# Will this change to a Trainium2 kernel pass its check?

The kernel runs 3 model parts in a row (ditxl, bertb, codegen350) on the 8 cores of one Trainium2 chip. It is written with Tile and Bass and kept as a source tree under src/, which a build step joins into one file. The check builds it, runs it in the instruction-level simulator with the race detector on, and compares the outputs with a reference. The source before the change passes.

## The change

~~~diff
--- a/src/bertb/config.py
+++ b/src/bertb/config.py
@@ -8,6 +8,6 @@
     return rank if rank < 6 else rank - 6
 B_V, B_O, G_A, B_A, B_DOWN, G_M, B_M, B_Q, B_K = 0, 6, 12, 18, 24, 30, 36, 42, 44
 C_GA, C_BA, C_UP, C_DOWN, ROWS = 46, 54, 62, 66, 74
-BROWS, WQKV, WO = 20, 22, 25
-WUP, WDN = (26, 27, 28, 29), (30, 31, 32, 36)
+BROWS, WQKV, WO = 18, 20, 23
+WUP, WDN = (26, 28, 29, 30), (31, 32, 33, 35)
 
--- a/src/codegen350/config.py
+++ b/src/codegen350/config.py
@@ -5,5 +5,5 @@
 EPS = 1e-5
 PIECE = 24
 GROUP = 8
-KEYS, WO, WQKV, VALUES, WUP, WDN = (35, 37, 33, 34), 38, 39, (42, 43, 44, 45), 46, 47
+KEYS, WO, WQKV, VALUES, WUP, WDN = (27, 34, 24, 25), 39, 36, (42, 43, 44, 45), 40, 41
 
--- a/src/codegen350/plan.py
+++ b/src/codegen350/plan.py
@@ -17,8 +17,9 @@
     return run(
         at,
         ("c_ya", [128, 8, XC, 48], BF, "boproj", "cqkv"), *((f"c_v{i}", CACHE, BF, "boproj", "cattn") for i in range(4)),
-        ("c_wqkv", [128, 3, KC, 128], BF, "boproj", "cqkv"),
     )
+def wqkv(at):
+    return run(at, ("c_wqkv", [128, 3, KC, 128], BF, "bup", "cqkv"))
 def wo(at):
     return run(at, ("c_wo", [128, D], BF, "boproj", "cout"))
 def weights(at):
--- a/src/common/sems.py
+++ b/src/common/sems.py
@@ -1,6 +1,6 @@
 from src.common.stream import NAMES as STREAM
 DITXL = (
-    "rows_m rows_1 rows_d co_pe co_dve md_pe md_act md_dve md_h md_ha x_m1 x_m2 sd_pe sd_dve sd_act x_st ln_nm ln_ev ln_evd ln_tp qk_pe qk_act qk_dve qv_pe qv_act qt_pe qt_act qt_dve own_pe own_dve "
+    "w_q w_v b1_pe b1_dve rows_m rows_1 rows_d co_pe co_dve md_pe md_act md_dve md_h md_ha x_m1 x_m2 sd_pe sd_dve sd_act x_st ln_nm ln_ev ln_evd ln_tp qk_pe qk_act qk_dve qv_pe qv_act qt_pe qt_act qt_dve own_pe own_dve "
     "x_mix0 x_mix1 op_pe op_dve op_act x_h2_00 x_h2_01 x_h2_02 x_h2_10 x_h2_11 x_h2_12 up_pe up_act dn_pe dn_dve "
     "x_ff_00 x_ff_01 x_ff_02 x_ff_10 x_ff_11 x_ff_12 rd_pe rd_dve "
     "ro_pe ro_act x_y0_0 x_y0_1"
@@ -11,5 +11,5 @@
 CODEGEN350 = (
     "rows_c cr_pe cr_dve ck_pe ck_act ck_dve x_hand_c cl_pe cl_dve cl_act cq_pe cq_dve cq_act cs_pe cs_dve cs_act cf_pe cf_act cf_dve x_part x_out"
 ).split()
-NAMES = ["su_pool", "su_fix", "hf_dve", "end", "sent", "sent_ff", "sent0", "own0", "sent1", "own1", "at_pe", "at_max", "at_row", "at_exp", "at_pv", "at_mix", *DITXL, *BERTB, *CODEGEN350, *STREAM]
+NAMES = ["su_pool", "su_fix", "end", "sent", "sent_ff", "sent0", "own0", "sent1", "own1", "at_pe", "at_max", "at_row", "at_exp", "at_pv", "at_mix", *DITXL, *BERTB, *CODEGEN350, *STREAM]
 
--- a/src/ditxl/columns.py
+++ b/src/ditxl/columns.py
@@ -1,6 +1,14 @@
 from src.common.kernel import ALU, BF
 from src.ditxl import config as c
 from src.ditxl.load import ROW_DMAS
+def first_biases(k, bank):
+    t, s = k.t, k.s
+    k.pe.wait_ge(s.rows_1, 16)
+    ps = k.bank(bank, dt=BF)[:, : c.M1]
+    k.pe.transpose(ps, t.d_rows1[:], t.ident[: c.M1, : c.M1]).then_inc(s.b1_pe, 1)
+    k.dve.wait_ge(s.b1_pe, 1)
+    k.dve.tensor_scalar(t.d_b1[:, 9:18], ps[:, 9:18], 1.0, None, ALU.add)
+    k.dve.tensor_copy(t.d_b1[:, 0:9], ps[:, 0:9]).then_inc(s.b1_dve, 1)
 def columns(k, bank):
     t, s = k.t, k.s
     k.pe.wait_ge(s.rows_d, 16 * ROW_DMAS)
--- a/src/ditxl/config.py
+++ b/src/ditxl/config.py
@@ -11,5 +11,5 @@
 AUG = 96
 M1, M2 = 18, 36
 B_MOD, B_O, B_DOWN, B_V, B_UP, B_Q, B_K, ROWS = 0, 36, 45, 54, 63, 68, 70, 72
-XO, WM1, X, WQ, WK, WV, WM2, WO, WUP, WDN, LOADS = 0, 2, 4, 10, 11, 12, 13, 15, 17, 18, 20
+XO, WM1, X, WK, WM2, WO, WUP, WDN, LOADS = 0, 2, 4, 10, 11, 13, 15, 16, 18
 
--- a/src/ditxl/heads.py
+++ b/src/ditxl/heads.py
@@ -1,25 +1,35 @@
 from src.common import attn
 from src.ditxl import config as c
-from src.ditxl import mod, qkv
+from src.ditxl import columns, mod, qkv
 def heads(k):
     t = k.t
     zero = dict(pe=0, max=0, row=0, exp=0, pv=0, mix=0)
     return attn.Heads(c.NT, c.E, c.AUG, c.SCALE, (0, 2, 6), (4, 5), (t.d_qT0, t.d_qT1), (t.d_kT0, t.d_kT1), t.d_vA, t.d_pT, t.d_nmax, t.d_rec, t.d_mix, zero)
 def run(k):
     a, s, pe = heads(k), k.s, k.pe
+    tile = lambda i: (attn.s_tile(k, a, 0, i), attn.maximum(k, a, 0, i))
+    bank = a.o_banks[1]
     qkv.tokens(k)
+    columns.columns(k, 4)
+    columns.second_biases(k)
+    qkv.turn(k, 0)
+    pe.wait_ge(s.co_dve, 1)
     qkv.v(k, 0)
-    qkv.turn(k, 0)
+    pe.wait_ge(s.qt_act, 1)
+    pe.wait_ge(s.qt_dve, 1)
+    tile(0)
+    qkv.turn(k, 1)
     qkv.v(k, 1)
-    qkv.turn(k, 1)
-    pe.wait_ge(s.qt_act, 1)
-    for i in range(c.NT):
-        if i < 3:
-            pe.wait_ge((s.qt_dve, s.qt_act, s.qt_dve)[i], (1, 2, 2)[i])
-        attn.s_tile(k, a, 0, i), attn.maximum(k, a, 0, i)
+    pe.wait_ge(s.qt_act, 2)
+    tile(1)
+    pe.wait_ge(s.qt_dve, 2)
+    tile(2)
     pe.wait_ge(s.qv_act, 2)
-    bank = a.o_banks[1]
-    attn.second_half(k, a, [
-        lambda: mod.second_sums(k, bank, 0, 18), lambda: mod.second_sums(k, bank, 18, 36), lambda: mod.second_rest(k, bank),
-        lambda: None, lambda: mod.second_rows(k, bank)])
+    mod.second_sums(k, bank)
+    tile(3)
+    mod.second_rest(k, bank)
+    tile(4)
+    mod.second_rows(k, bank)
+    tile(5)
+    attn.second_half(k, a)
 
--- a/src/ditxl/ln1.py
+++ b/src/ditxl/ln1.py
@@ -16,9 +16,9 @@
     if j >= 2:
         pe.wait_ge(s.ln_ev, j - 1)
         pe.wait_ge(s.ln_evd, j - 1)
-    slot, xh = k.bank(3 * (j % 2), 3), t.d_xh[:, j % 3, :].rearrange("n (p f) -> n p f", f=c.KC)
+    slot, xh = k.bank(3 * (j % 2), 3), t.d_xh[:, j % 3, :]
     for f in range(c.KC):
-        last = pe.matmul(slot[:, 128 * f : 128 * f + 128], xh[:, :, f], t.ident[:], start=True, stop=True)
+        last = pe.matmul(slot[:, 128 * f : 128 * f + 128], xh[:, 128 * f : 128 * f + 128], t.ident[:], start=True, stop=True)
     last.then_inc(s.ln_tp, 1)
 def empty(k, j):
     t, s, act, dve = k.t, k.s, k.act, k.dve
--- a/src/ditxl/load.py
+++ b/src/ditxl/load.py
@@ -1,11 +1,14 @@
 from src.common.stream import issue, issue_by_rank
 from src.ditxl import config as c
-def early_rows(k):
+def early(k):
     t, act, g = k.t, k.act, lambda n: k.ins["ditxl_" + n]
+    kp = lambda w: w.rearrange("(k p) n -> p k n", p=128)
     act.wait_ge(k.s.su_pool, 1)
     act.dma_start(t.d_cond[0:1, :], g("cond")[:, 0:128]).then_inc(k.s.rows_m, 16)
     act.dma_start(t.d_cond[1:2, :16], g("cond")[:, 128:144]).then_inc(k.s.rows_m, 16)
-    act.dma_start(t.d_bm1[:], g("b_mod")[0 : 2 * c.D].rearrange("(m p k) -> p m k", m=2, k=c.KC)).then_inc(k.s.rows_1, 16)
+    act.dma_start(t.d_rows1[:], g("b_mod")[0 : 2 * c.D].rearrange("(n p) -> n p", p=128)).then_inc(k.s.rows_1, 16)
+    act.dma_start(t.d_wqkv[:, 0], kp(g("w_q"))).then_inc(k.s.w_q, 16)
+    k.pool.dma_start(t.d_wqkv[:, 2], kp(g("w_v"))).then_inc(k.s.w_v, 16)
 def rows(k):
     t, sp, g = k.t, k.sp, lambda n: k.ins["ditxl_" + n]
     sp.wait_ge(k.s.su_pool, 2)
@@ -27,7 +30,7 @@
     issue_by_rank(k, c.XO, 2, lambda r: [(t.d_xo[c.L * h : c.L * (h + 1), :], xr[r, h]) for h in range(2)])
     issue(k, c.WM1, [(t.d_wm1[:], wm[0:128, :one]), (t.d_wm1b[:], wm[128:144, :one])])
     issue(k, c.X, [(t.d_x[:, j, :], x[:, j, :]) for j in range(c.NT)])
-    issue(k, c.WQ, [(t.d_wqkv[:, i], g("w_" + n).rearrange("(p k) n -> p k n", k=c.KC)) for i, n in enumerate("qkv")])
+    issue(k, c.WK, [(t.d_wqkv[:, 1], g("w_k").rearrange("(k p) n -> p k n", p=128))])
 def second(k):
     t, g = k.t, lambda n: k.ins["ditxl_" + n]
     kp = lambda w: w.rearrange("(k p) n -> p k n", p=128)
--- a/src/ditxl/mod.py
+++ b/src/ditxl/mod.py
@@ -1,5 +1,5 @@
 from src.common import exchange
-from src.common.kernel import ACT, ALU, AX, BF
+from src.common.kernel import ACT, ALU, BF
 from src.common.setup import IDENT
 from src.common.stream import RING
 from src.ditxl import config as c
@@ -18,16 +18,12 @@
     k.dve.wait_ge(s.md_dve, 2)
     k.dve.wait_ge(s.md_act, 1)
     k.dve.scalar_tensor_tensor(t.d_silu[:], t.d_th[:], 1.0, t.d_half[:], ALU.add, ALU.mult).then_inc(s.md_dve, 1)
-def sender_sums(k):
-    k.dve.wait_ge(k.s.su_pool, IDENT + 1)
-    for m in range(2):
-        k.dve.reduce_sum(k.t.half16[:, m : m + 1], k.t.ident_f[:16, 8 * m : 8 * m + 8], axis=AX.X).then_inc(k.s.hf_dve, 1)
-def sums(k, ps, w, blocks, load, first):
+def sums(k, ps, w, blocks, load):
     t, s, pe = k.t, k.s, k.pe
     pe.wait_ge(k.ring[load % RING], 16 * (load // RING + 1))
     pe.wait_ge(s.md_dve, 3)
     for b in blocks:
-        pe.matmul(ps[:, b : b + 1], w[:, 128 * b : 128 * b + 128], t.d_silu[:, 0:1], start=first and b == blocks[0], stop=False, skip_group_check=True)
+        pe.matmul(ps[:, b : b + 1], w[:, 128 * b : 128 * b + 128], t.d_silu[:, 0:1], start=b == 0, stop=False, skip_group_check=True)
 def rest(k, ps, w, n, load, mine, pe_at):
     t, s, pe, dve = k.t, k.s, k.pe, k.dve
     pe.wait_ge(k.ring[load % RING], 16 * (load // RING + 1))
@@ -44,28 +40,27 @@
     dve.wait_ge(s.md_pe, pe_at + 2)
     dve.tensor_copy(out[:], ps[:n, :128]).then_inc(s.md_dve, 1)
     k.pool.wait_ge(s.md_dve, dve_at + 2)
+def total(k, bank, n, every, sem, dve_at):
+    t, s, pe = k.t, k.s, k.pe
+    pe.wait_ge(sem, exchange.RECV)
+    pe.wait_ge(s.md_dve, dve_at + 2)
+    for r in range(8):
+        last = pe.matmul(k.bank(bank)[:, :n], every[:, r, :], t.ident_f[:n, :n], start=r == 0, stop=r == 7)
+    last.then_inc(s.md_pe, 1)
 def first(k, bank):
-    t = k.t
-    ps = k.bank(bank)
-    sums(k, ps, t.d_wm1, range(c.M1), c.WM1, True)
+    t, ps = k.t, k.bank(bank)
+    sums(k, ps, t.d_wm1, range(c.M1), c.WM1)
     rest(k, ps, t.d_wm1b, c.M1, c.WM1 + 1, t.d_m1, 1)
     rows(k, ps, c.M1, t.d_m1, t.d_m1r, 1, 3)
-    exchange.gather(k, t.d_m1a[:].rearrange("q (f n) -> q f n", n=128), t.d_m1r[:], k.s.x_m1, "R (m f) n -> S (m R) f n", m=2)
+    exchange.gather(k, t.d_m1a[:], t.d_m1r[:], k.s.x_m1, "R b f -> S b R f")
 def first_total(k, bank):
-    t, s, pe, dve = k.t, k.s, k.pe, k.dve
-    pe.wait_ge(s.x_m1, exchange.RECV)
-    pe.wait_ge(s.md_dve, 5)
-    pe.wait_ge(s.hf_dve, 2)
-    ps = k.bank(bank)[:, : c.M1]
-    parts = t.d_m1a[:].rearrange("q (p j) -> q p j", j=c.KC)
-    for j in range(c.KC):
-        last = pe.matmul(ps[:, 2 * j : 2 * j + 2], parts[:, :, j], t.half16[:], start=True, stop=True)
-    last.then_inc(s.md_pe, 1)
-    v = ps.rearrange("p (j m) -> p j m", m=2)
+    t, s, dve = k.t, k.s, k.dve
+    total(k, bank, c.M1, t.d_m1a, s.x_m1, 3)
+    ps = k.bank(bank)
     dve.wait_ge(s.md_pe, 4)
-    dve.wait_ge(s.rows_1, 16)
-    dve.tensor_add(t.d_sh1[:], v[:, :, 0], t.d_bm1[:, 0, :]).then_inc(s.md_dve, 1)
-    dve.scalar_tensor_tensor(t.d_sc1[:], v[:, :, 1], 1.0, t.d_bm1[:, 1, :], ALU.add, ALU.add).then_inc(s.md_dve, 1)
+    dve.wait_ge(s.b1_dve, 1)
+    dve.tensor_add(t.d_sh1[:], ps[:, 0:9], t.d_b1[:, 0:9]).then_inc(s.md_dve, 1)
+    dve.tensor_add(t.d_sc1[:], ps[:, 9:18], t.d_b1[:, 9:18]).then_inc(s.md_dve, 1)
 def apply_first(k):
     t, s, dve, act = k.t, k.s, k.dve, k.act
     dve.wait_ge(s.md_dve, 7)
@@ -80,8 +75,8 @@
             act.activation(t.d_hT[:, j, :], t.d_xT[:, j, :], ACT.Identity, bias=sh, scale=sc).then_inc(s.md_ha, 1)
         else:
             dve.tensor_scalar(t.d_hT[:, j, :], t.d_xT[:, j, :], sc, sh, ALU.mult, ALU.add).then_inc(s.md_h, 1)
-def second_sums(k, bank, b0, b1):
-    sums(k, k.bank(bank), k.t.d_wm2, range(b0, b1), c.WM2, b0 == 0)
+def second_sums(k, bank):
+    sums(k, k.bank(bank), k.t.d_wm2, range(c.M2), c.WM2)
 def second_rest(k, bank):
     rest(k, k.bank(bank), k.t.d_wm2b, c.M2, c.WM2 + 1, k.t.d_m2, 4)
 def second_rows(k, bank):
@@ -89,12 +84,8 @@
     rows(k, k.bank(bank), c.M2, t.d_m2, t.d_m2r, 4, 7)
     exchange.gather(k, t.d_m2a[:], t.d_m2r[:], k.s.x_m2, "R b f -> S b R f")
 def second_total(k, bank):
-    t, s, pe, dve = k.t, k.s, k.pe, k.dve
-    pe.wait_ge(s.x_m2, exchange.RECV)
-    pe.wait_ge(s.md_dve, 9)
-    for r in range(8):
-        last = pe.matmul(k.bank(bank)[:, : c.M2], t.d_m2a[:, r, :], t.ident_f[: c.M2, : c.M2], start=r == 0, stop=r == 7)
-    last.then_inc(s.md_pe, 1)
+    t, s, dve = k.t, k.s, k.dve
+    total(k, bank, c.M2, t.d_m2a, s.x_m2, 7)
     b = t.d_cols
     dve.wait_ge(s.md_pe, 7)
     dve.wait_ge(s.co_dve, 3)
--- a/src/ditxl/plan.py
+++ b/src/ditxl/plan.py
@@ -7,7 +7,7 @@
     return run(
         at,
         ("d_rows", [ROWS, 128], BF, "load", "ln1"), ("d_cols", [128, ROWS], F32, "ln1", "nout"), ("d_bm", [128, M2], F32, "ln1", "attn"),
-        ("d_bm1", [128, 2, KC], BF, "load", "ln1"), ("d_cond", [2, 128], BF, "load", "ln1"), ("d_cc", [128, 2], F32, "ln1", "ln1"),
+        ("d_rows1", [M1, 128], BF, "load", "ln1"), ("d_b1", [128, M1], F32, "ln1", "ln1"), ("d_cond", [2, 128], BF, "load", "ln1"), ("d_cc", [128, 2], F32, "ln1", "ln1"),
         ("d_th", [128, 2], F32, "ln1", "ln1"), ("d_half", [128, 2], F32, "ln1", "ln1"), ("d_silu", [128, 2], BF, "ln1", "attn"),
         ("d_m1", [128, M1], F32, "ln1", "ln1"), ("d_m1r", [M1, 128], F32, "ln1", "ln1"),
         ("d_sh1", col, F32, "ln1", "qkv"), ("d_sc1", col, F32, "ln1", "qkv"),
@@ -39,7 +39,7 @@
         ("d_xb", ch, F32, "attn", f), ("d_mT", ch, BF, f, f), ("d_rb", ch, BF, f, f), ("d_c", ch, BF, f, f),
         ("d_sq", ch, BF, f, f), ("d_rstd", [128, 2, L], F32, f, f), ("d_t", ch, BF, f, f),
     )
-    blocks, _ = run(mid, ("d_m1a", [16, D], F32, "load", "ln1"), ("d_m2a", [M2, 8, 128], F32, "load", "attn"))
+    blocks, _ = run(mid, ("d_m1a", [M1, 8, 128], F32, "load", "ln1"), ("d_m2a", [M2, 8, 128], F32, "load", "attn"))
     last, end = run(
         mid,
         ("d_h2", ch, BF, f, "upn"), ("d_out", [L, 2, D], BF, "upn", "nout"), ("d_r", ch, F32, f, "nout"), ("d_y", ch, BF, "dnc", "boproj"),
--- a/src/ditxl/qkv.py
+++ b/src/ditxl/qkv.py
@@ -15,8 +15,8 @@
 FIXED = 7
 def tokens(k):
     t, s, pe = k.t, k.s, k.pe
-    for i in (c.WQ, c.WK):
-        pe.wait_ge(k.ring[i % RING], 16 * (i // RING + 1))
+    pe.wait_ge(s.w_q, 16)
+    pe.wait_ge(k.ring[c.WK % RING], 16 * (c.WK // RING + 1))
     for j in range(c.KC):
         pe.wait_ge((s.md_h, s.md_h, s.md_ha)[j % 3], (2 * (j // 3) + 1, 2 * (j // 3) + 2, j // 3 + 1)[j % 3])
         for n in range(c.NT):
@@ -31,8 +31,7 @@
 def v(k, u):
     t, s, pe, act = k.t, k.s, k.pe, k.act
     if u == 0:
-        pe.wait_ge(k.ring[c.WV % RING], 16 * (c.WV // RING + 1))
-        act.wait_ge(s.su_fix, FIXED)
+        pe.wait_ge(s.w_v, 16)
     ps = k.bank(V_BANK[u])
     for i in range(3):
         for j in range(c.KC):
@@ -55,10 +54,13 @@
         last.then_inc(s.qt_pe, 1)
     q, kk = (t.d_qT0, t.d_qT1)[h], (t.d_kT0, t.d_kT1)[h]
     col = lambda at: t.d_cols[: c.E, at + h : at + h + 1]
+    act.wait_ge(s.co_dve, 1)
+    act.wait_ge(s.su_fix, FIXED)
     act.wait_ge(s.qt_pe, 2 * h + 1)
     act.activation(q[: c.E, :], k.bank(TURN_BANK[h][0], 2)[: c.E, : c.T], ACT.Identity, bias=col(c.B_Q)).then_inc(s.qt_act, 1)
     if h == 0:
         dve.wait_ge(s.su_fix, FIXED)
+        dve.wait_ge(s.co_dve, 1)
     dve.wait_ge(s.qt_pe, 2 * h + 2)
     dve.tensor_scalar(kk[: c.E, :], k.bank(TURN_BANK[h][1], 2)[: c.E, : c.T], col(c.B_K), None, ALU.add).then_inc(s.qt_dve, 1)
 
--- a/src/plan.py
+++ b/src/plan.py
@@ -7,7 +7,7 @@
 f, z = "load", "cout"
 CONST, at = run(
     0,
-    ("ident", [128, 128], BF, f, z), ("ones", [128, 128], BF, f, z), ("ident_f", [128, 128], F32, f, z), ("half16", [16, 2], F32, f, z), ("eps6", [128, 1], F32, f, z), ("eps5", [128, 1], F32, f, z),
+    ("ident", [128, 128], BF, f, z), ("ones", [128, 128], BF, f, z), ("ident_f", [128, 128], F32, f, z), ("eps6", [128, 1], F32, f, z), ("eps5", [128, 1], F32, f, z),
 )
 D_COLS, at = d.columns(at)
 B_COLS, at = b.columns(at)
@@ -27,15 +27,16 @@
 ROWS, FIRST_AT = d.rows(ROWS_AT)
 B_ACTS, acts_end = b.acts(ROWS_AT)
 B_FIRST, k2_at = b.first(FIRST_AT)
+C_WQKV, _ = c.wqkv(FIRST_AT)
 C_ACTS, c_acts_end = c.acts(FIRST_AT + 13824)
-K2, k3_at = c.key(k2_at, 2, "oproj")
-K3, end = c.key(k3_at, 3, "oproj")
+K2, k3_at = c.key(k2_at, 2, "load")
+K3, end = c.key(k3_at, 3, "load")
 PLAN = CONST + D_COLS + B_COLS + C_CONSTS + EARLY + D_FF + B_FF + C_VALUES + C_WEIGHTS + MIDDLE + B_OVER_WO + B_OVER_FF
-PLAN += C_WO + ROWS + B_ACTS + B_FIRST + C_ACTS + K0 + K1 + K2 + K3
+PLAN += C_WQKV + C_WO + ROWS + B_ACTS + B_FIRST + C_ACTS + K0 + K1 + K2 + K3
 FREE = END - BASE - end
 assert values_end <= b_ff_at and k0_end <= MIDDLE_AT and weights_end <= k0_at and over_wo_end <= ff_at and wo_end <= ROWS_AT
 assert c_acts_end <= k2_at and acts_end <= FIRST_AT, (c_acts_end - k2_at, acts_end - FIRST_AT)
 assert FREE >= 0, FREE
 BEFORE = ("c_row", "c_cs", "c_one", "c_csc", "c_swap")
-LAST = {n for n, *_ in C_CONSTS + C_VALUES + C_WEIGHTS + C_WO + C_ACTS + K0 + K1 + K2 + K3 if n not in BEFORE} | {"ident", "ones", "eps5", "b_cols"}
+LAST = {n for n, *_ in C_CONSTS + C_VALUES + C_WEIGHTS + C_WO + C_WQKV + C_ACTS + K0 + K1 + K2 + K3 if n not in BEFORE} | {"ident", "ones", "eps5", "b_cols"}
 
--- a/src/schedule.py
+++ b/src/schedule.py
@@ -14,23 +14,20 @@
 def start(k):
     k.act.preload_act_table_set("exp_and_others")
     setup.constants(k)
+    load.early(k)
     qkv.fixed(k)
-    load.early_rows(k)
-    mod.sender_sums(k)
     stats.own(k, 6)
     mod.silu(k, 7)
     k.act.preload_act_table_set("natural_log_exp_and_others")
+    columns.first_biases(k, 5)
     mod.first(k, 7)
-    columns.columns(k, 4)
-    columns.second_biases(k)
     stats.columns(k, 6)
     for j in range(7):
         if j < 6:
             ln1.scale(k, j), ln1.turn(k, j)
         if j:
             ln1.empty(k, j - 1)
-        if j == 2:
-            mod.first_total(k, 7)
+    mod.first_total(k, 7)
     mod.apply_first(k)
 def ditxl(k):
     heads.run(k)
--- a/src/stream_order.py
+++ b/src/stream_order.py
@@ -10,28 +10,27 @@
     b.rows(k)
     b.first(k)
     g.rows(k)
-    b.up(k, 0)
+    g.keys(k, 2), g.keys(k, 3)
     wait(s.x_mix0, RECV)
     wait(s.at_pv, 2)
+    b.up(k, 0), g.keys(k, 0)
+    wait(s.x_h2_02, RECV)
     b.up(k, 1), b.up(k, 2)
-    wait(s.x_h2_02, RECV)
-    b.up(k, 3), b.down(k, 0)
     wait(s.x_hand1, RECV)
     wait(s.op_pe, 10)
-    b.down(k, 1), b.down(k, 2), g.keys(k, 2), g.keys(k, 3), g.keys(k, 0)
+    b.up(k, 3), b.down(k, 0), b.down(k, 1), b.down(k, 2)
     wait(s.x_bmix, RECV)
     wait(s.up_pe, 10)
     wait(s.dn_pe, 18)
-    b.down(k, 3)
-    g.keys(k, 1), g.out(k)
+    g.keys(k, 1), b.down(k, 3)
+    wait(s.bo_pe, 3)
+    g.qkv(k), g.out(k)
+    wait(s.bu_pe, 3)
+    g.ff(k)
     wait(s.rd_pe, 6)
     wait(s.sent_ff, 96)
-    g.qkv(k)
     g.values(k, 0), g.values(k, 1)
 def in_codegen(k):
-    s, wait = k.s, k.sp.wait_ge
-    wait(s.x_hand_c, RECV)
+    k.sp.wait_ge(k.s.x_hand_c, RECV)
     g.values(k, 2), g.values(k, 3)
-    wait(s.bu_pe, 3)
-    g.ff(k)
 
~~~

## Review

The change moves SBUF tiles, load slots and waits. Where in src/plan.py do the key tiles K0 to K3 and the ditxl rows lie?

~~~text
$ cat -n src/plan.py | sed -n '1,60p'
1	from concourse import mybir
2	from src.common.arena import BASE, END, run
3	from src.bertb import plan as b
4	from src.codegen350 import plan as c
5	from src.ditxl import plan as d
6	BF, F32 = mybir.dt.bfloat16, mybir.dt.float32
7	f, z = "load", "cout"
8	CONST, at = run(
9	    0,
10	    ("ident", [128, 128], BF, f, z), ("ones", [128, 128], BF, f, z), ("ident_f", [128, 128], F32, f, z), ("half16", [16, 2], F32, f, z), ("eps6", [128, 1], F32, f, z), ("eps5", [128, 1], F32, f, z),
11	)
12	D_COLS, at = d.columns(at)
13	B_COLS, at = b.columns(at)
14	C_CONSTS, EARLY_AT = c.consts(at)
15	EARLY, MIDDLE_AT = d.early(EARLY_AT)
16	D_FF, b_ff_at = d.ff(EARLY_AT)
17	B_FF, k0_at = b.ff(b_ff_at)
18	K0, k0_end = c.key(k0_at, 0, "oproj")
19	C_VALUES, values_end = c.values(EARLY_AT)
20	C_WEIGHTS, weights_end = c.weights(b_ff_at)
21	MIDDLE, ROWS_AT = d.middle(MIDDLE_AT)
22	ff_at = MIDDLE_AT + 20736
23	B_OVER_WO, over_wo_end = b.over_wo(MIDDLE_AT)
24	B_OVER_FF, k1_at = b.over_ff(ff_at)
25	K1, wo_at = c.key(k1_at, 1, "boproj")
26	C_WO, wo_end = c.wo(wo_at)
27	ROWS, FIRST_AT = d.rows(ROWS_AT)
28	B_ACTS, acts_end = b.acts(ROWS_AT)
29	B_FIRST, k2_at = b.first(FIRST_AT)
30	C_ACTS, c_acts_end = c.acts(FIRST_AT + 13824)
31	K2, k3_at = c.key(k2_at, 2, "oproj")
32	K3, end = c.key(k3_at, 3, "oproj")
33	PLAN = CONST + D_COLS + B_COLS + C_CONSTS + EARLY + D_FF + B_FF + C_VALUES + C_WEIGHTS + MIDDLE + B_OVER_WO + B_OVER_FF
34	PLAN += C_WO + ROWS + B_ACTS + B_FIRST + C_ACTS + K0 + K1 + K2 + K3
35	FREE = END - BASE - end
36	assert values_end <= b_ff_at and k0_end <= MIDDLE_AT and weights_end <= k0_at and over_wo_end <= ff_at and wo_end <= ROWS_AT
37	assert c_acts_end <= k2_at and acts_end <= FIRST_AT, (c_acts_end - k2_at, acts_end - FIRST_AT)
38	assert FREE >= 0, FREE
39	BEFORE = ("c_row", "c_cs", "c_one", "c_csc", "c_swap")
40	LAST = {n for n, *_ in C_CONSTS + C_VALUES + C_WEIGHTS + C_WO + C_ACTS + K0 + K1 + K2 + K3 if n not in BEFORE} | {"ident", "ones", "eps5", "b_cols"}
~~~

The diff adds c_wqkv at FIRST_AT, where line 29 of src/plan.py puts b.first; lines 31 and 32 put K2 and K3 behind b.first. In src/bertb/plan.py, which bertb tiles lie at FIRST_AT, and until which phase?

~~~text
$ cat -n src/bertb/plan.py | sed -n '1,32p'
1	from concourse import mybir
2	from src.common.arena import run
3	from src.bertb.config import D, E, FF, HC, KC, L, NT, ROWS, T
4	BF, F32 = mybir.dt.bfloat16, mybir.dt.float32
5	def columns(at):
6	    return run(at, ("b_rows", [ROWS, 128], BF, "load", "qkv"), ("b_cols", [128, ROWS], F32, "qkv", "cout"), ("b_up", [HC, 128], BF, "load", "bup"))
7	UP, DN = [128, KC, 768], [128, 6, D]
8	def first(at):
9	    return run(
10	        at,
11	        ("b_wqkv", [128, 3, KC, 128], BF, "load", "bqkv"), ("b_wo", [128, KC, D], BF, "load", "boproj"), ("b_pT", [128, 2, NT, T], BF, "battn", "battn"),
12	        ("b_wup0", UP, BF, "load", "bup"), ("b_wup1", UP, BF, "load", "bup"),
13	    )
14	def ff(at):
15	    return run(at, ("b_wup2", UP, BF, "oproj", "bup"), ("b_wup3", UP, BF, "oproj", "bup"), ("b_wdn0", DN, BF, "oproj", "bdn"))
16	def over_wo(at):
17	    return run(at, ("b_wdn1", DN, BF, "upc", "bdn"), ("b_wdn2", DN, BF, "upc", "bdn"), ("b_out", [L, D], BF, "bout", "bout"))
18	def over_ff(at):
19	    return run(at, ("b_wdn3", DN, BF, "boproj", "bdn"), ("b_hid", [128, HC, L], BF, "bup", "bdn"), ("b_x1b", [128, KC, L], F32, "boproj", "bdn"))
20	def acts(at):
21	    ch = [128, KC, L]
22	    return run(
23	        at,
24	        ("b_xa", [128, 8, KC, L], BF, "upc", "bqkv"),
25	        *((f"b_{n}{h}", [128, T], BF, "upc", "battn") for n in ("qT", "kT") for h in range(2)),
26	        ("b_vT", [128, T], BF, "bqkv", "bqkv"), ("b_vA", [128, NT, 2, E + 1], BF, "upc", "battn"),
27	        ("b_nmax", [128, 2 * NT], BF, "battn", "battn"), ("b_rec", [128, NT, 1], F32, "battn", "battn"),
28	        ("b_mix", [128, NT, 128], BF, "battn", "battn"), ("b_mr", [L, 8, 128], BF, "upc", "boproj"), ("b_mT", ch, BF, "boproj", "boproj"),
29	        ("b_xb", ch, F32, "bqkv", "boproj"), ("b_r", ch, F32, "boproj", "bdn"), ("b_rb", ch, BF, "boproj", "bdn"), ("b_c", ch, BF, "boproj", "bdn"),
30	        ("b_sq", ch, BF, "boproj", "bdn"), ("b_rstd", [128, L], F32, "boproj", "bdn"), ("b_t", ch, BF, "boproj", "bdn"),
31	        ("b_x1", ch, BF, "boproj", "bdn"), ("b_y", ch, BF, "bdn", "bout"),
32	    )
~~~

At FIRST_AT lie b_wqkv until bqkv, then b_wo until boproj, in lines 8 to 13 of src/bertb/plan.py. The new c_wqkv overlaps one or both. The config constants number the loads of a ring. In src/common/stream.py, how long is the ring, which semaphore does a load increment, and what wait stands before reuse?

~~~text
$ cat -n src/common/stream.py | sed -n '1,14p'
1	RING = 10
2	NAMES = [f"stream{i}" for i in range(RING)]
3	def issue(k, first, loads):
4	    for i, (dst, src) in enumerate(loads, first):
5	        if i >= RING:
6	            k.sp.wait_ge(k.ring[i % RING], 16 * (i // RING))
7	        k.sp.dma_start(dst, src).then_inc(k.ring[i % RING], 16)
8	def issue_by_rank(k, first, count, loads_of):
9	    for i in range(first, first + count):
10	        if i >= RING:
11	            k.sp.wait_ge(k.ring[i % RING], 16 * (i // RING))
12	    for arm in k.sp.switch_core_id(n=128):
13	        for i, (dst, src) in enumerate(loads_of(arm.logical % 8), first):
14	            k.sp.dma_start(dst, src).then_inc(k.ring[i % RING], 16)
~~~

Lines 1 to 7 of src/common/stream.py show a ring of 10: from load 10 on, load i first waits for load i minus 10. Do the loads of src/codegen350/load.py match the new slot numbers?

~~~text
$ cat -n src/codegen350/load.py | sed -n '1,21p'
1	from src.common.stream import issue
2	from src.codegen350 import config as c
3	def rows(k):
4	    t, sp, g = k.t, k.sp, lambda n: k.ins["codegen350_" + n]
5	    for dst, src in ((t.c_cs[:, 0, :], g("cos")[:, :]), (t.c_cs[:, 1, :], g("sin")[:, :]), (t.c_bdn[:], g("b_down").rearrange("(a d) -> a d", a=1))):
6	        sp.dma_start(dst, src).then_inc(k.s.rows_c, 16)
7	def piece(k, name, i, tile, load):
8	    src = k.ins["codegen350_" + name][c.PIECE * i : c.PIECE * (i + 1)]
9	    issue(k, load, [(tile[:].rearrange("s b h e -> s (b h) e"), src.rearrange("b h s e -> s (b h) e"))])
10	def keys(k, i):
11	    piece(k, "k_past", i, (k.t.c_k0, k.t.c_k1, k.t.c_k2, k.t.c_k3)[i], c.KEYS[i])
12	def values(k, i):
13	    piece(k, "v_past", i, (k.t.c_v0, k.t.c_v1, k.t.c_v2, k.t.c_v3)[i], c.VALUES[i])
14	def qkv(k):
15	    w = lambda n: k.ins["codegen350_w_" + n].rearrange("(k p) n -> p k n", p=128)
16	    issue(k, c.WQKV, [(k.t.c_wqkv[:, i], w(n)) for i, n in enumerate("qkv")])
17	def out(k):
18	    issue(k, c.WO, [(k.t.c_wo[:], k.ins["codegen350_w_o"][:, :])])
19	def ff(k):
20	    w = lambda n: k.ins["codegen350_" + n].rearrange("(k p) n -> p k n", p=128)
21	    issue(k, c.WUP, [(k.t.c_wup[:], w("w_up")), (k.t.c_wdn[:], w("w_down"))])
~~~

In src/bertb/load.py, how many loads belong to each of the new bertb slot numbers?

~~~text
$ cat -n src/bertb/load.py | sed -n '1,30p'
1	from src.common.stream import issue, issue_by_rank
2	from src.bertb import config as c
3	ROW_DMAS = 11
4	def rows(k):
5	    t, sp = k.t, k.sp
6	    sp.wait_ge(k.s.su_pool, 9)
7	    for at, name, n in (
8	        (c.B_V, "bertb_b_v", 6), (c.B_O, "bertb_b_o", 6), (c.G_A, "bertb_g_a", 6), (c.B_A, "bertb_b_a", 6), (c.B_DOWN, "bertb_b_down", 6),
9	        (c.G_M, "bertb_g_m", 6), (c.B_M, "bertb_b_m", 6), (c.C_GA, "codegen350_g_a", 8), (c.C_BA, "codegen350_b_a", 8),
10	        (c.C_UP, "codegen350_b_up", 4), (c.C_DOWN, "codegen350_b_down", 8),
11	    ):
12	        sp.dma_start(t.b_rows[at : at + n, :], k.ins[name].rearrange("(n p) -> n p", p=128)).then_inc(k.s.rows_b, 16)
13	    sp.dma_start(t.b_up[:], k.ins["bertb_b_up"].rearrange("(n p) -> n p", p=128)).then_inc(k.s.rows_u, 16)
14	def first(k):
15	    t, g = k.t, lambda n: k.ins["bertb_" + n]
16	    def mine(rank):
17	        at = slice(128 * c.pair(rank), 128 * c.pair(rank) + 128)
18	        small = [(t.b_rows[i : i + 2, :64], g("b_" + n)[at].rearrange("(h e) -> h e", e=64)) for i, n in ((c.B_Q, "q"), (c.B_K, "k"))]
19	        return small + [(t.b_wqkv[:, i], g("w_" + n)[:, at].rearrange("(k p) n -> p k n", p=128)) for i, n in enumerate("qkv")]
20	    issue_by_rank(k, c.BROWS, 5, mine)
21	    issue(k, c.WO, [(t.b_wo[:], g("w_o").rearrange("(k p) n -> p k n", p=128))])
22	def cut(k, i):
23	    g = lambda n: k.ins["bertb_" + n].rearrange("(k p) n -> p k n", p=128)
24	    t = k.t
25	    up, dn = (t.b_wup0, t.b_wup1, t.b_wup2, t.b_wup3)[i], (t.b_wdn0, t.b_wdn1, t.b_wdn2, t.b_wdn3)[i]
26	    return (up[:], g("w_up")[:, :, 768 * i : 768 * i + 768]), (dn[:], g("w_down")[:, 6 * i : 6 * i + 6, :])
27	def up(k, i):
28	    issue(k, c.WUP[i], [cut(k, i)[0]])
29	def down(k, i):
30	    issue(k, c.WDN[i], [cut(k, i)[1]])
~~~

The engine order of each kernel part decides some of the waits that stand before a load. In which order are the parts issued in src/schedule.py?

~~~text
$ cat -n src/schedule.py | sed -n '1,80p'
1	from concourse import mybir
2	from src.bertb import ff, qkv as bqkv
3	from src.bertb import heads as bheads
4	from src.bertb import oproj as boproj
5	from src.bertb import out as bout
6	from src.codegen350 import ff as cff
7	from src.codegen350 import keys, rot, scores
8	from src.codegen350 import qkv as cqkv
9	from src import stream_order as stream
10	from src.plan import LAST
11	from src.common import exchange, setup
12	from src.ditxl import columns, down, heads, ln1, load, mod, oproj, out, own, qkv, stats, up
13	BF = mybir.dt.bfloat16
14	def start(k):
15	    k.act.preload_act_table_set("exp_and_others")
16	    setup.constants(k)
17	    qkv.fixed(k)
18	    load.early_rows(k)
19	    mod.sender_sums(k)
20	    stats.own(k, 6)
21	    mod.silu(k, 7)
22	    k.act.preload_act_table_set("natural_log_exp_and_others")
23	    mod.first(k, 7)
24	    columns.columns(k, 4)
25	    columns.second_biases(k)
26	    stats.columns(k, 6)
27	    for j in range(7):
28	        if j < 6:
29	            ln1.scale(k, j), ln1.turn(k, j)
30	        if j:
31	            ln1.empty(k, j - 1)
32	        if j == 2:
33	            mod.first_total(k, 7)
34	    mod.apply_first(k)
35	def ditxl(k):
36	    heads.run(k)
37	    mod.second_total(k, 0)
38	    oproj.send_mix(k)
39	    own.own_rows(k, 2)
40	    bqkv.columns(k, 6)
41	    for u in range(2):
42	        oproj.project(k, u)
43	        oproj.ln2(k, u)
44	        oproj.send_h2(k, u)
45	    for p in range(3):
46	        up.up(k, 0, p)
47	    down.residual(k, 0)
48	    down.down(k, 0, 0, 7)
49	    down.total(k, 0, 0), bqkv.hand_over(k, 0)
50	    down.down(k, 0, 7, 9)
51	    down.total(k, 0, 1), bqkv.hand_over(k, 1)
52	    up.up(k, 1, 0)
53	    down.total(k, 0, 2)
54	    up.up(k, 1, 1)
55	def bertb(k):
56	    bqkv.fixed(k)
57	    boproj.residual(k)
58	    bqkv.products(k), bqkv.empty(k)
59	    bheads.run(k, lambda: up.up(k, 1, 2), [lambda m=m: down.down(k, 1, m, m + 1) for m in range(9)])
60	    boproj.send_mix(k, 8)
61	    k.pe.wait_ge(k.s.at_mix, 8)
62	    for r in range(4):
63	        keys.turn(k, r)
64	    rot.ranks(k), rot.masks(k)
65	    keys.turned(k, k.pe, 4)
66	    boproj.project(k), boproj.ln(k)
67	    down.residual(k, 1)
68	    for p in range(3):
69	        down.total(k, 1, p)
70	    out.rows(k, 0), out.rows(k, 1)
71	    ff.up(k), ff.residual(k)
72	    for r in range(4, 8):
73	        keys.turn(k, r)
74	    ff.down(k)
75	    keys.turned(k, k.pe, 8)
76	    ff.ln(k)
77	    cqkv.hand_over(k)
78	    bout.rows(k)
79	    rot.rotation(k, 1)
80	    k.pe.wait_ge(k.s.br_act, 1)
~~~

Tiles of the ditxl plan bound the overlaps. In src/ditxl/plan.py, which tiles lie at the offsets of the early, middle and rows groups, and until which phase?

~~~text
$ cat -n src/ditxl/plan.py | sed -n '1,53p'
1	from concourse import mybir
2	from src.common.arena import run
3	from src.ditxl.config import D, E, KC, L, M1, M2, NT, ROWS, T
4	BF, F32 = mybir.dt.bfloat16, mybir.dt.float32
5	def columns(at):
6	    col = [128, KC]
7	    return run(
8	        at,
9	        ("d_rows", [ROWS, 128], BF, "load", "ln1"), ("d_cols", [128, ROWS], F32, "ln1", "nout"), ("d_bm", [128, M2], F32, "ln1", "attn"),
10	        ("d_bm1", [128, 2, KC], BF, "load", "ln1"), ("d_cond", [2, 128], BF, "load", "ln1"), ("d_cc", [128, 2], F32, "ln1", "ln1"),
11	        ("d_th", [128, 2], F32, "ln1", "ln1"), ("d_half", [128, 2], F32, "ln1", "ln1"), ("d_silu", [128, 2], BF, "ln1", "attn"),
12	        ("d_m1", [128, M1], F32, "ln1", "ln1"), ("d_m1r", [M1, 128], F32, "ln1", "ln1"),
13	        ("d_sh1", col, F32, "ln1", "qkv"), ("d_sc1", col, F32, "ln1", "qkv"),
14	        ("d_m2", [128, M2], F32, "qkv", "attn"), ("d_m2r", [M2, 128], F32, "qkv", "attn"),
15	        ("d_mod", [128, 4, KC], F32, "attn", "nout"), ("d_mbo", col, F32, "attn", "oproj"), ("d_mbd", col, F32, "attn", "nout"),
16	        ("d_st", [2 * L, 3, 6], F32, "ln1", "ln1"), ("d_mv", [2 * L, 2], F32, "ln1", "ln1"), ("d_sr", [2, 2 * L], F32, "ln1", "ln1"),
17	        ("d_sra", [2, 2, 8, L], F32, "load", "ln1"), ("d_mc", [128, NT, 2], F32, "ln1", "ln1"), ("d_rs", [128, NT], F32, "ln1", "ln1"),
18	        ("d_nmax", [128, 2 * NT], BF, "attn", "attn"), ("d_rec", [128, NT, 1], F32, "attn", "attn"),
19	    )
20	def early(at):
21	    x, at = run(at, ("d_x", [128, NT, D], BF, "load", "ln1"), ("d_xh", [128, 3, D], BF, "ln1", "ln1"))
22	    p, _ = run(x[0][3], ("d_pT", [128, 2, NT, T], BF, "attn", "attn"))
23	    qk, _ = run(x[0][3], ("d_qk", [128, NT, 288], BF, "qkv", "qkv"))
24	    xt, at = run(at, ("d_xT", [128, KC, T], BF, "ln1", "ln1"), ("d_wm1", [128, 128 * M1], BF, "load", "ln1"), ("d_wm1b", [16, 128 * M1], BF, "load", "ln1"))
25	    w, _ = run(xt[0][3], ("d_wm2", [128, 128 * M2], BF, "qkv", "attn"), ("d_wm2b", [16, 128 * M2], BF, "qkv", "attn"))
26	    rest, at = run(
27	        at,
28	        ("d_hT", [128, KC, T], BF, "ln1", "qkv"), ("d_wqkv", [128, 3, KC, 144], BF, "load", "qkv"),
29	        *((f"d_{n}T{h}", [128, T], BF, "load", "attn") for n in "qk" for h in range(2)), ("d_vA", [128, NT, 2, E + 1], BF, "load", "attn"),
30	    )
31	    return x + p + qk + xt + w + rest, at
32	def middle(at):
33	    return run(at, ("d_wo", [128, KC, D], BF, "load", "oproj"), ("d_wup", [128, KC, 576], BF, "load", "battn"), ("d_wdn", [128, 5, D], BF, "load", "nout"))
34	def rows(at):
35	    ch, f = [128, 2, KC, L], "oproj"
36	    first, mid = run(
37	        at,
38	        ("d_mix", [128, NT, 144], BF, "attn", "attn"), ("d_mr", [L, 2, 8, 144], BF, "load", f), ("d_xo", [2 * L, D], BF, "load", f),
39	        ("d_xb", ch, F32, "attn", f), ("d_mT", ch, BF, f, f), ("d_rb", ch, BF, f, f), ("d_c", ch, BF, f, f),
40	        ("d_sq", ch, BF, f, f), ("d_rstd", [128, 2, L], F32, f, f), ("d_t", ch, BF, f, f),
41	    )
42	    blocks, _ = run(mid, ("d_m1a", [16, D], F32, "load", "ln1"), ("d_m2a", [M2, 8, 128], F32, "load", "attn"))
43	    last, end = run(
44	        mid,
45	        ("d_h2", ch, BF, f, "upn"), ("d_out", [L, 2, D], BF, "upn", "nout"), ("d_r", ch, F32, f, "nout"), ("d_y", ch, BF, "dnc", "boproj"),
46	    )
47	    return first + blocks + last, end
48	def ff(at):
49	    return run(
50	        at,
51	        ("d_h2a", [128, 2, 8, KC, L], BF, "oproj", "battn"), ("d_hid", [128, 5, 384], BF, "upc", "dnn"),
52	        ("d_part", [128, 8, KC, L], BF, "dnc", "nout"), ("d_pr", [128, 2, 8, KC, L], BF, "oproj", "nout"),
53	    )
~~~

Hazards so far: c_wqkv over b_wqkv and b_wo; keys loaded early over other tiles; bank 4 and 5 reuse by columns. In src/ditxl/mod.py, which waits cover the sums?

~~~text
$ cat -n src/ditxl/mod.py | sed -n '1,80p'
1	from src.common import exchange
2	from src.common.kernel import ACT, ALU, AX, BF
3	from src.common.setup import IDENT
4	from src.common.stream import RING
5	from src.ditxl import config as c
6	def silu(k, bank):
7	    t, s = k.t, k.s
8	    k.pe.wait_ge(s.su_pool, IDENT)
9	    k.pe.wait_ge(s.rows_m, 32)
10	    ps = k.bank(bank, dt=BF)[:, :2]
11	    k.pe.transpose(ps, t.d_cond[:], t.ident[:2, :2]).then_inc(s.md_pe, 1)
12	    k.dve.wait_ge(s.md_pe, 1)
13	    k.dve.tensor_copy(t.d_cc[:], ps).then_inc(s.md_dve, 1)
14	    k.act.wait_ge(s.md_dve, 1)
15	    k.act.activation(t.d_th[:], t.d_cc[:], ACT.Tanh, scale=0.5).then_inc(s.md_act, 1)
16	    k.dve.wait_ge(s.md_dve, 1)
17	    k.dve.tensor_scalar(t.d_half[:], t.d_cc[:], 0.5, None, ALU.mult).then_inc(s.md_dve, 1)
18	    k.dve.wait_ge(s.md_dve, 2)
19	    k.dve.wait_ge(s.md_act, 1)
20	    k.dve.scalar_tensor_tensor(t.d_silu[:], t.d_th[:], 1.0, t.d_half[:], ALU.add, ALU.mult).then_inc(s.md_dve, 1)
21	def sender_sums(k):
22	    k.dve.wait_ge(k.s.su_pool, IDENT + 1)
23	    for m in range(2):
24	        k.dve.reduce_sum(k.t.half16[:, m : m + 1], k.t.ident_f[:16, 8 * m : 8 * m + 8], axis=AX.X).then_inc(k.s.hf_dve, 1)
25	def sums(k, ps, w, blocks, load, first):
26	    t, s, pe = k.t, k.s, k.pe
27	    pe.wait_ge(k.ring[load % RING], 16 * (load // RING + 1))
28	    pe.wait_ge(s.md_dve, 3)
29	    for b in blocks:
30	        pe.matmul(ps[:, b : b + 1], w[:, 128 * b : 128 * b + 128], t.d_silu[:, 0:1], start=first and b == blocks[0], stop=False, skip_group_check=True)
31	def rest(k, ps, w, n, load, mine, pe_at):
32	    t, s, pe, dve = k.t, k.s, k.pe, k.dve
33	    pe.wait_ge(k.ring[load % RING], 16 * (load // RING + 1))
34	    for b in range(n):
35	        last = pe.matmul(ps[:, b : b + 1], w[:, 128 * b : 128 * b + 128], t.d_silu[:16, 1:2], start=False, stop=True, skip_group_check=True)
36	    last.then_inc(s.md_pe, 1)
37	    dve.wait_ge(s.md_pe, pe_at + 1)
38	    dve.tensor_copy(mine[:], ps[:, :n]).then_inc(s.md_dve, 1)
39	def rows(k, ps, n, mine, out, pe_at, dve_at):
40	    t, s, pe, dve = k.t, k.s, k.pe, k.dve
41	    pe.wait_ge(s.md_dve, dve_at + 1)
42	    pe.wait_ge(s.su_pool, IDENT + 1)
43	    pe.matmul(ps[:n, :128], mine[:], t.ident_f[:], start=True, stop=True).then_inc(s.md_pe, 1)
44	    dve.wait_ge(s.md_pe, pe_at + 2)
45	    dve.tensor_copy(out[:], ps[:n, :128]).then_inc(s.md_dve, 1)
46	    k.pool.wait_ge(s.md_dve, dve_at + 2)
47	def first(k, bank):
48	    t = k.t
49	    ps = k.bank(bank)
50	    sums(k, ps, t.d_wm1, range(c.M1), c.WM1, True)
51	    rest(k, ps, t.d_wm1b, c.M1, c.WM1 + 1, t.d_m1, 1)
52	    rows(k, ps, c.M1, t.d_m1, t.d_m1r, 1, 3)
53	    exchange.gather(k, t.d_m1a[:].rearrange("q (f n) -> q f n", n=128), t.d_m1r[:], k.s.x_m1, "R (m f) n -> S (m R) f n", m=2)
54	def first_total(k, bank):
55	    t, s, pe, dve = k.t, k.s, k.pe, k.dve
56	    pe.wait_ge(s.x_m1, exchange.RECV)
57	    pe.wait_ge(s.md_dve, 5)
58	    pe.wait_ge(s.hf_dve, 2)
59	    ps = k.bank(bank)[:, : c.M1]
60	    parts = t.d_m1a[:].rearrange("q (p j) -> q p j", j=c.KC)
61	    for j in range(c.KC):
62	        last = pe.matmul(ps[:, 2 * j : 2 * j + 2], parts[:, :, j], t.half16[:], start=True, stop=True)
63	    last.then_inc(s.md_pe, 1)
64	    v = ps.rearrange("p (j m) -> p j m", m=2)
65	    dve.wait_ge(s.md_pe, 4)
66	    dve.wait_ge(s.rows_1, 16)
67	    dve.tensor_add(t.d_sh1[:], v[:, :, 0], t.d_bm1[:, 0, :]).then_inc(s.md_dve, 1)
68	    dve.scalar_tensor_tensor(t.d_sc1[:], v[:, :, 1], 1.0, t.d_bm1[:, 1, :], ALU.add, ALU.add).then_inc(s.md_dve, 1)
69	def apply_first(k):
70	    t, s, dve, act = k.t, k.s, k.dve, k.act
71	    dve.wait_ge(s.md_dve, 7)
72	    dve.wait_ge(s.ln_ev, c.NT)
73	    dve.wait_ge(s.ln_evd, c.NT)
74	    act.wait_ge(s.md_dve, 7)
75	    act.wait_ge(s.ln_ev, c.NT)
76	    act.wait_ge(s.ln_evd, c.NT)
77	    for j in range(c.KC):
78	        sc, sh = t.d_sc1[:, j : j + 1], t.d_sh1[:, j : j + 1]
79	        if j % 3 == 2:
80	            act.activation(t.d_hT[:, j, :], t.d_xT[:, j, :], ACT.Identity, bias=sh, scale=sc).then_inc(s.md_ha, 1)
~~~

In src/ditxl/qkv.py, which PSUM banks do tokens, turn and v use, and which waits guard them, now that columns with bank 4 runs between tokens and turn?

~~~text
$ cat -n src/ditxl/qkv.py | sed -n '1,63p'
1	from src.common.kernel import ACT, ALU
2	from src.common.stream import RING
3	from src.ditxl import config as c
4	TILE_BANK = (6, 7, 0, 1, 2, 3)
5	V_BANK = (4, 5)
6	TURN_BANK = ((6, 0), (2, 6))
7	def fixed(k):
8	    t, s, pool = k.t, k.s, k.pool
9	    todo = [(t.d_vA[:, :, :, c.E : c.E + 1], 1.0)] + [(v[64:128, :], 0.0) for v in (t.d_qT0, t.d_kT0, t.d_qT1, t.d_kT1)]
10	    todo += [(v[c.AUG : c.AUG + 1, :], 1.0) for v in (t.d_kT0, t.d_kT1)]
11	    pool.wait_ge(s.su_pool, 9)
12	    for i, (out, value) in enumerate(todo):
13	        pool.wait_ge(s.su_fix, i)
14	        pool.memset(out, value).then_inc(s.su_fix, 1)
15	FIXED = 7
16	def tokens(k):
17	    t, s, pe = k.t, k.s, k.pe
18	    for i in (c.WQ, c.WK):
19	        pe.wait_ge(k.ring[i % RING], 16 * (i // RING + 1))
20	    for j in range(c.KC):
21	        pe.wait_ge((s.md_h, s.md_h, s.md_ha)[j % 3], (2 * (j // 3) + 1, 2 * (j // 3) + 2, j // 3 + 1)[j % 3])
22	        for n in range(c.NT):
23	            last = pe.matmul(k.bank(TILE_BANK[n])[:, :288], t.d_hT[:, j, 128 * n : 128 * n + 128], t.d_wqkv[:, 0:2, j, :], start=j == 0, stop=j == c.KC - 1)
24	            if j == c.KC - 1:
25	                last.then_inc(s.qk_pe, 1)
26	    for n in range(c.NT):
27	        engine, done = ((k.act, s.qk_act), (k.dve, s.qk_dve))[n % 2]
28	        engine.wait_ge(s.qk_pe, n + 1)
29	        src = k.bank(TILE_BANK[n])[:, :288]
30	        (engine.copy(t.d_qk[:, n, :], src) if engine is k.act else engine.tensor_copy(t.d_qk[:, n, :], src)).then_inc(done, 1)
31	def v(k, u):
32	    t, s, pe, act = k.t, k.s, k.pe, k.act
33	    if u == 0:
34	        pe.wait_ge(k.ring[c.WV % RING], 16 * (c.WV // RING + 1))
35	        act.wait_ge(s.su_fix, FIXED)
36	    ps = k.bank(V_BANK[u])
37	    for i in range(3):
38	        for j in range(c.KC):
39	            n = 128 * (3 * u + i)
40	            last = pe.matmul(ps[:, 144 * i : 144 * i + 144], t.d_hT[:, j, n : n + 128], t.d_wqkv[:, 2, j, :], start=j == 0, stop=j == c.KC - 1)
41	    last.then_inc(s.qv_pe, 1)
42	    act.wait_ge(s.qv_pe, u + 1)
43	    act.copy(t.d_vA[:, 3 * u : 3 * u + 3, :, : c.E], ps[:, :432].rearrange("p (i h e) -> p i h e", i=3, h=2)).then_inc(s.qv_act, 1)
44	def turn(k, h):
45	    t, s, pe, act, dve = k.t, k.s, k.pe, k.act, k.dve
46	    pe.wait_ge(s.qk_act, 3)
47	    pe.wait_ge(s.qk_dve, 3)
48	    if h == 1:
49	        pe.wait_ge(s.qt_act, 1)
50	    for i in range(2):
51	        ps = k.bank(TURN_BANK[h][i], 2)
52	        for n in range(c.NT):
53	            at = 144 * i + c.E * h
54	            last = pe.matmul(ps[: c.E, 128 * n : 128 * n + 128], t.d_qk[:, n, at : at + c.E], t.ident[:], start=True, stop=True)
55	        last.then_inc(s.qt_pe, 1)
56	    q, kk = (t.d_qT0, t.d_qT1)[h], (t.d_kT0, t.d_kT1)[h]
57	    col = lambda at: t.d_cols[: c.E, at + h : at + h + 1]
58	    act.wait_ge(s.qt_pe, 2 * h + 1)
59	    act.activation(q[: c.E, :], k.bank(TURN_BANK[h][0], 2)[: c.E, : c.T], ACT.Identity, bias=col(c.B_Q)).then_inc(s.qt_act, 1)
60	    if h == 0:
61	        dve.wait_ge(s.su_fix, FIXED)
62	    dve.wait_ge(s.qt_pe, 2 * h + 2)
63	    dve.tensor_scalar(kk[: c.E, :], k.bank(TURN_BANK[h][1], 2)[: c.E, : c.T], col(c.B_K), None, ALU.add).then_inc(s.qt_dve, 1)
~~~

The change calls attn.second_half without the list of extra steps. In src/common/attn.py, which banks and waits do s_tile and maximum use?

~~~text
$ cat -n src/common/attn.py | sed -n '1,80p'
1	from src.common.kernel import ACT, ALU, AX
2	class Heads:
3	    def __init__(self, n, e, aug, scale, slots, o_banks, qT, kT, vA, pT, nmax, rec, mix, base):
4	        self.n, self.e, self.aug, self.scale, self.slots, self.o_banks = n, e, aug, scale, slots, o_banks
5	        self.qT, self.kT, self.vA, self.pT, self.nmax, self.rec, self.mix = qT, kT, vA, pT, nmax, rec, mix
6	        self.b = base
7	def slot(k, a, r):
8	    return k.bank(a.slots[r % 3], 2 if a.n > 4 else 1)
9	def spans(a):
10	    return [(x, min(512, 128 * a.n - x)) for x in range(0, 128 * a.n, 512)]
11	def s_tile(k, a, h, i):
12	    s, pe, n, b = k.s, k.pe, a.n, a.b
13	    if h == 0 and i >= 3:
14	        pe.wait_ge(s.at_max, b["max"] + i - 2)
15	    elif h == 1 and i == 0:
16	        pe.wait_ge(s.at_max, b["max"] + n - 1)
17	    elif h == 1 and i == 1:
18	        pe.wait_ge(s.at_row, b["row"] + 1)
19	    elif h == 1:
20	        pe.wait_ge(s.at_exp, b["exp"] + i - 1)
21	    r = i if h == 0 else n + 1 + 2 * i
22	    ps = slot(k, a, r)
23	    for x, w in spans(a):
24	        last = pe.matmul(ps[:, x : x + w], a.qT[h][:, 128 * i : 128 * i + 128], a.kT[h][:, x : x + w], start=True, stop=True)
25	    last.then_inc(s.at_pe, 1)
26	def maximum(k, a, h, i):
27	    s, dve, n = k.s, k.dve, a.n
28	    r = i if h == 0 else n + 1 + 2 * i
29	    dve.wait_ge(s.at_pe, a.b["pe"] + r + 1)
30	    dve.reduce_max(a.nmax[:, h * n + i : h * n + i + 1], slot(k, a, r)[:, : 128 * n], axis=AX.X, negate=True).then_inc(s.at_max, 1)
31	def row(k, a, h):
32	    s, pe, n, b = k.s, k.pe, a.n, a.b
33	    r = n if h == 0 else 3 * n + 1
34	    pe.wait_ge(s.at_max, b["max"] + n * (h + 1))
35	    if h == 1:
36	        pe.wait_ge(s.at_exp, b["exp"] + n - 1)
37	    ps = slot(k, a, r)
38	    for i in range(n):
39	        last = pe.matmul(ps[a.aug : a.aug + 1, 128 * i : 128 * i + 128], a.nmax[:, h * n + i : h * n + i + 1], k.t.ident[:], start=True, stop=True)
40	    last.then_inc(s.at_pe, 1)
41	def empty_row(k, a, h, engine):
42	    n = a.n
43	    r = n if h == 0 else 3 * n + 1
44	    engine.wait_ge(k.s.at_pe, a.b["pe"] + r + 1)
45	    out, ps = a.qT[h][a.aug : a.aug + 1, :], slot(k, a, r)[a.aug : a.aug + 1, : 128 * n]
46	    (engine.copy(out, ps) if engine is k.act else engine.tensor_copy(out, ps)).then_inc(k.s.at_row, 1)
47	def t_tile(k, a, h, i):
48	    s, pe, n, b = k.s, k.pe, a.n, a.b
49	    if i == 0:
50	        pe.wait_ge(s.at_row, b["row"] + h + 1)
51	    if h == 0:
52	        pe.wait_ge(s.at_max, b["max"] + n + i)
53	    elif i == 1:
54	        pe.wait_ge(s.at_exp, b["exp"] + n)
55	    elif i >= 3:
56	        pe.wait_ge(s.at_exp, b["exp"] + n + i - 2)
57	    r = n + 2 + 2 * i if h == 0 else 3 * n + 2 + i
58	    ps = slot(k, a, r)
59	    for x, w in spans(a):
60	        last = pe.matmul(ps[:, x : x + w], a.kT[h][:, 128 * i : 128 * i + 128], a.qT[h][:, x : x + w], start=True, stop=True)
61	    last.then_inc(s.at_pe, 1)
62	def exp(k, a, h, i):
63	    s, act, n = k.s, k.act, a.n
64	    r = n + 2 + 2 * i if h == 0 else 3 * n + 2 + i
65	    act.wait_ge(s.at_pe, a.b["pe"] + r + 1)
66	    act.activation(a.pT[:, h, i, :], slot(k, a, r)[:, : 128 * n], ACT.Exp, scale=a.scale).then_inc(s.at_exp, 1)
67	def pv(k, a, h, i):
68	    s, pe, n = k.s, k.pe, a.n
69	    pe.wait_ge(s.at_exp, a.b["exp"] + h * n + i + 1)
70	    w = a.e + 1
71	    o = k.bank(a.o_banks[h])
72	    for j in range(n):
73	        last = pe.matmul(o[:, w * j : w * j + w], a.pT[:, h, i, 128 * j : 128 * j + 128], a.vA[:, i, h, :w], start=i == 0 and j == 0, stop=i == n - 1, skip_group_check=True)
74	    if i == n - 1:
75	        last.then_inc(s.at_pv, 1)
76	def finish(k, a, h):
77	    s, dve, n, w = k.s, k.dve, a.n, a.e + 1
78	    o = k.bank(a.o_banks[h])[:, : n * w].rearrange("p (j w) -> p j w", w=w)
79	    dve.wait_ge(s.at_pv, a.b["pv"] + h + 1)
80	    if h == 1:
~~~

Bank 4: v(0) now waits co_dve 1. The wait bo_pe 3 of the new stream order guards c_wqkv. In src/bertb/oproj.py, does bo_pe 3 stand after the last read of b_wo, and what waits come before it on the tensor engine?

~~~text
$ cat -n src/bertb/oproj.py | sed -n '1,39p'
1	from src.common import exchange
2	from src.common.kernel import ALU, BF
3	from src.common.norm_t import Norm, norm
4	from src.common.stream import RING
5	from src.bertb import config as c
6	TURN, GROUP, STATS = 0, (4, 5), (6, 7)
7	def residual(k):
8	    t, s, dve = k.t, k.s, k.dve
9	    dve.wait_ge(s.rd_dve, 7)
10	    dve.wait_ge(s.bc_dve, 1)
11	    dve.tensor_tensor(t.b_xb[:], t.d_y[:, 0, : c.KC, :], t.b_cols[:, c.B_O : c.B_O + 6].unsqueeze(2).to_broadcast([128, c.KC, c.L]), ALU.add).then_inc(s.bo_dve, 1)
12	def send_mix(k, at_mix):
13	    k.pool.wait_ge(k.s.at_mix, at_mix)
14	    exchange.scatter(k, k.t.b_mr[:], k.t.b_mix[:], k.s.x_bmix, "R (S b) i f -> S (i b) R f")
15	def project(k):
16	    t, s, pe, dve = k.t, k.s, k.pe, k.dve
17	    ps = k.bank(TURN, dt=BF)[:, : c.KC * c.L].rearrange("p (f l) -> p f l", l=c.L)
18	    pe.wait_ge(s.x_bmix, exchange.RECV)
19	    for f in range(c.KC):
20	        last = pe.transpose(ps[:, f, :], t.b_mr[:, f, :], t.ident[: c.L, : c.L])
21	    last.then_inc(s.bo_pe, 1)
22	    dve.wait_ge(s.bo_pe, 1)
23	    dve.tensor_tensor(t.b_mT[:], ps, t.b_cols[:, c.B_V : c.B_V + 6].unsqueeze(2).to_broadcast([128, c.KC, c.L]), ALU.add).then_inc(s.bo_dve, 1)
24	    pe.wait_ge(k.ring[c.WO % RING], 16 * (c.WO // RING + 1))
25	    pe.wait_ge(s.bo_dve, 2)
26	    for g in range(2):
27	        out = k.bank(GROUP[g])[:, : 3 * c.L]
28	        for m in range(3):
29	            f = 3 * g + m
30	            for j in range(c.KC):
31	                last = pe.matmul(out[:, c.L * m : c.L * m + c.L], t.b_wo[:, j, 128 * f : 128 * f + 128], t.b_mT[:, j, :], start=j == 0, stop=j == c.KC - 1)
32	        last.then_inc(s.bo_pe, 1)
33	        dve.wait_ge(s.bo_pe, 2 + g)
34	        f = slice(3 * g, 3 * g + 3)
35	        dve.tensor_tensor(t.b_r[:, f, :], out.rearrange("p (f l) -> p f l", l=c.L), t.b_xb[:, f, :], ALU.add).then_inc(s.bo_dve, 1)
36	def ln(k):
37	    t, s = k.t, k.s
38	    m = Norm(t.b_r[:], t.b_rb[:], t.b_c[:], t.b_sq[:], t.b_rstd[:], t.b_t[:], t.eps5[:], c.D, STATS, (s.bo_pe, s.bo_dve, s.bo_act), {"pe": 3, "dve": 2, "act": 0})
39	    norm(k, m, 2, t.b_x1[:], t.b_cols[:, c.G_A : c.G_A + 6], t.b_cols[:, c.B_A : c.B_A + 6])
~~~

bo_pe 3 follows the last read of b_wo. In src/codegen350/keys.py, which key tiles are turned in the first four groups, and could the tensor engine wait there for a load that the new stream order holds back?

~~~text
$ cat -n src/codegen350/keys.py | sed -n '1,34p'
1	from src.common.kernel import BF
2	from src.common.stream import RING
3	from src.codegen350 import config as c
4	GROUPS = c.B // c.GROUP
5	def tile(k, b):
6	    t = k.t
7	    return (t.c_k0, t.c_k1, t.c_k2, t.c_k3)[b // c.PIECE], b % c.PIECE
8	def key_t(k, b):
9	    v, i = tile(k, b)
10	    return v[:, i, :, :].rearrange("p h e -> p (h e)")
11	ORDER = (6, 7, 8, 9, 10, 11, 0, 1, 2, 3, 4, 5)
12	BANKS = (0, 6, 7)
13	def turn(k, r):
14	    s, pe, engine = k.s, k.pe, (k.act, k.dve)[r % 2]
15	    first = c.GROUP * ORDER[r]
16	    v, i = tile(k, first)
17	    if i == 0:
18	        n = c.KEYS[first // c.PIECE]
19	        pe.wait_ge(k.ring[n % RING], 16 * (n // RING + 1))
20	    if r >= 3:
21	        pe.wait_ge((s.ck_act, s.ck_dve)[(r - 3) % 2], (r - 3) // 2 + 1)
22	    ps = k.bank(BANKS[r % 3], dt=BF)
23	    for b in range(c.GROUP):
24	        last = pe.transpose(ps[:, 128 * b : 128 * b + 128], v[:, i + b, :, :].rearrange("p h e -> p (h e)"), k.t.ident[:])
25	    last.then_inc(s.ck_pe, 1)
26	    engine.wait_ge(s.ck_pe, r + 1)
27	    out, src = v[:, i : i + c.GROUP, :, :].rearrange("p b h e -> p b (h e)"), ps.rearrange("p (b n) -> p b n", n=128)
28	    if engine is k.act:
29	        engine.copy(out, src).then_inc(s.ck_act, 1)
30	    else:
31	        engine.tensor_copy(out, src).then_inc(s.ck_dve, 1)
32	def turned(k, engine, n):
33	    engine.wait_ge(k.s.ck_act, n // 2)
34	    engine.wait_ge(k.s.ck_dve, n // 2)
~~~

Piece 2 and 3 are turned first. Does the changed kernel pass?

## Verdict

1. c_wqkv moves to FIRST_AT, over b_wqkv and the start of b_wo. Its loads wait for bo_pe 3, which follows both b_wo groups (bertb/oproj.py 26-32); the arena phases boproj and bup do not meet. Closed.
2. K2 and K3 load early, but lie past b.first, where the plan puts nothing else. K0 lies over d_qT, d_kT and d_vA; at_pv 2 follows their last reads in attn.py. Closed.
3. Ring: slots 18 to 45 follow the issue order. keys.turn takes pieces 2, 3, then 0, then 1; before bo_pe 3 the tensor engine waits for pieces 2 and 3, and project waits for x_bmix, b_wo and bo_dve 2. No cycle found.
4. Columns use bank 4 after tokens; md_h follows ln_ev and ln_evd, and v(0) waits for co_dve 1. Bank 5 of first_biases is read before md_dve 4, which the tensor engine awaits. The new second sums wait for qv_act 2, and row waits for the last maximum, behind the copies. Closed.
5. w_q, w_k, w_v, xT and the first biases all change to the k-p feature order together; the added 1 moves to d_b1. Values agree.
6. Open: shape rules of the 18-row gather and the line for the bertb WQKV slot were not read; the 36-row gather has the same pattern, so likely harmless.

Forecast: passes.

## The check

~~~text
tile_stack_ditxl_bertb_codegen350.py: 42 modules, 1698 lines
Relative error of output 0 in the simulator: 2.491e-03
Relative error of output 1 in the simulator: 5.698e-03
Relative error of output 2 in the simulator: 7.312e-03
1 passed
~~~

## What the pass rests on

The check printed that the changed kernel passed. The wait for bo_pe 3 before g.qkv guards b_wo bytes that c_wqkv takes over. The docs are searched for the race detector.

~~~text
$ grep -rnE 'RaceCondition|race detector|happens.before|potentially conflicting' docs
(library or docs, not printed)
~~~

In the changed src/stream_order.py, what stands between the wait for dn_pe 18 and the loads of c_wqkv apart from the wait for bo_pe 3?

~~~text
$ cat -n src/stream_order.py | sed -n '5,36p'
5	def before_codegen(k):
6	    s, wait = k.s, k.sp.wait_ge
7	    d.first(k)
8	    d.rows(k)
9	    d.second(k)
10	    b.rows(k)
11	    b.first(k)
12	    g.rows(k)
13	    g.keys(k, 2), g.keys(k, 3)
14	    wait(s.x_mix0, RECV)
15	    wait(s.at_pv, 2)
16	    b.up(k, 0), g.keys(k, 0)
17	    wait(s.x_h2_02, RECV)
18	    b.up(k, 1), b.up(k, 2)
19	    wait(s.x_hand1, RECV)
20	    wait(s.op_pe, 10)
21	    b.up(k, 3), b.down(k, 0), b.down(k, 1), b.down(k, 2)
22	    wait(s.x_bmix, RECV)
23	    wait(s.up_pe, 10)
24	    wait(s.dn_pe, 18)
25	    g.keys(k, 1), b.down(k, 3)
26	    wait(s.bo_pe, 3)
27	    g.qkv(k), g.out(k)
28	    wait(s.bu_pe, 3)
29	    g.ff(k)
30	    wait(s.rd_pe, 6)
31	    wait(s.sent_ff, 96)
32	    g.values(k, 0), g.values(k, 1)
33	def in_codegen(k):
34	    k.sp.wait_ge(k.s.x_hand_c, RECV)
35	    g.values(k, 2), g.values(k, 3)
~~~

Lines 22 to 27 of src/stream_order.py show that the wait for bo_pe 3 alone names the bertb projection. Does dropping it break the kernel?

In src/stream_order.py line 26 the wait for bo_pe 3 holds the c_wqkv loads until the bertb projection has read b_wo. Both tiles share bytes from FIRST_AT + 4608 to FIRST_AT + 6144: b_wqkv takes 3*6*128*2 = 4608 bytes and c_wqkv takes 3*8*128*2 = 6144. The third load (w_v) writes from byte 4096 on. The waits for x_bmix, up_pe 10 and dn_pe 18 can be met before project multiplies by b_wo. Without line 26 nothing seen orders the w_v load after these reads.

~~~diff
--- a/src/stream_order.py
+++ b/src/stream_order.py
@@ -23,7 +23,6 @@
     wait(s.up_pe, 10)
     wait(s.dn_pe, 18)
     g.keys(k, 1), b.down(k, 3)
-    wait(s.bo_pe, 3)
     g.qkv(k), g.out(k)
     wait(s.bu_pe, 3)
     g.ff(k)
~~~

Data race: the race detector most likely names the DMA write of c_wqkv against a tensor-engine read of b_wo.

~~~text
tile_stack_ditxl_bertb_codegen350.py: 42 modules, 1697 lines
E   concourse.bass_interp.WorkerRaceCondition: Worker process crashed during simulation: 1 (exit code 1), 2 (exit code 1), 3 (exit code 1), 4 (exit code 1), 5 (exit code 1), 6 (exit code 1), 7 (exit code 1), 8 (exit code 1)
E   Worker 1 raised bass_rust.RaceCondition: Single-core race (core 0)
E   WRITE(timed_kernel/c_wqkv_179) without proper synchronization with prior op READ(timed_kernel/b_wo_219) which is PE instruction #980, but this WRITE is only synchronized with PE instructions through #941. The current op is SDMA packets on HWDGE queue of SP (qSPDynamicHW) engines 0,1,2,3,4,5,6,7,8,9,10,11,12,13,14,15 (#61 on engine 0).
E   Prior Instruction I-3600 :  PE Matmult wait:S[bo_dve]>=2 out=[dt.float32@banks_set+2048:[[4096, 128], [1, 48]]] in=[dt.bfloat16@timed_kernel/b_mT_208_set:[[288, 128], [1, 48]], dt.bfloat16@timed_kernel/b_wo_219_set:[[4608, 128], [1, 128]]] start_tensor_calc=True stop_tensor_calc=False tile_size=(128, 128) tile_position=(0, 0)  layer=timed_kernel
E   Current Instruction I-1506 :  SP DMACopy wait:S[stream8]>=48 out=[dt.bfloat16@timed_kernel/c_wqkv_179_set+2048:[[3072, 128], [128, 8], [1, 128]]] in=[dt.bfloat16@codegen350_w_v_set:[[128, 128], [16384, 8], [1, 128]]] queue=qSPDynamicHW mode=Copy oob_is_err=True cce_op=AluOpType.bypass single_packet=False ant_dge_precooked=True  update:S[stream8]+=16 layer=timed_kernel
E   Prior READ AP: PhysicalAccessPattern(ap=[[4608, 128], [1, 128]], offset=0, dtype=dt.bfloat16, dynamic_ap_info=None, memref='timed_kernel/b_wo_219', memsetref='timed_kernel/b_wo_219_set', shape_register=None, bass_ap=None)
E   Current WRITE AP: PhysicalAccessPattern(ap=[[3072, 128], [128, 8], [1, 128]], offset=2048, dtype=dt.bfloat16, dynamic_ap_info=None, memref='timed_kernel/c_wqkv_179', memsetref='timed_kernel/c_wqkv_179_set', shape_register=None, bass_ap=None)
E   Shadow view of prior READ:1685
E   Shadow view of current WRITE:1815
E   Prior Instruction Traceback:
E     File "test_sim_stack_ditxl_bertb_codegen350.py", line 1161, in test_tile_stack_ditxl_bertb_codegen350
E       _rtest()
E     File "test_sim_stack_ditxl_bertb_codegen350.py", line 867, in test_tile_stack_ditxl_bertb_codegen350
E       _ret = tile_stack_ditxl_bertb_codegen350_kernel(tc, ins, outs)
E     File "src/main.py:27, in tile_stack_ditxl_bertb_codegen350_kernel
E       schedule__program(k)
E     File "src/schedule.py:105, in schedule__program
E       schedule__bertb(k)
E     File "src/schedule.py:63, in schedule__bertb
E       bertb_oproj__project(k), bertb_oproj__ln(k)
E     File "src/bertb/oproj.py:31, in bertb_oproj__project
E       last = pe.matmul(out[:, bertb_config__L * m : bertb_config__L * m + bertb_config__L], t.b_wo[:, j, 128 * f : 128 * f + 128], t.b_mT[:, j, :], start=j == 0, stop=j == bertb_config__KC - 1)
E   Current Instruction Traceback:
E     File "test_sim_stack_ditxl_bertb_codegen350.py", line 1161, in test_tile_stack_ditxl_bertb_codegen350
E       _rtest()
E     File "test_sim_stack_ditxl_bertb_codegen350.py", line 867, in test_tile_stack_ditxl_bertb_codegen350
E       _ret = tile_stack_ditxl_bertb_codegen350_kernel(tc, ins, outs)
E     File "src/main.py:27, in tile_stack_ditxl_bertb_codegen350_kernel
E       schedule__program(k)
E     File "src/schedule.py:102, in schedule__program
E       stream_order__before_codegen(k)
E     File "src/stream_order.py:26, in stream_order__before_codegen
E       codegen350_load__qkv(k), codegen350_load__out(k)
E     File "src/codegen350/load.py:16, in codegen350_load__qkv
E       common_stream__issue(k, codegen350_config__WQKV, [(k.t.c_wqkv[:, i], w(n)) for i, n in enumerate("qkv")])
E     File "src/common/stream.py:7, in common_stream__issue
E       k.sp.dma_start(dst, src).then_inc(k.ring[i % common_stream__RING], 16)
E   caused by RuntimeError: in instruction I-1506: OpDebugInfo(OpDebugInfoData { op_name: None, tensorizer_id: None, filename: Some("tile_stack_ditxl_bertb_codegen350.py"), lineno: Some(38), bass_funcname: Some("common_stream__issue"), kernel_name: Some("test_tile_stack_ditxl_bertb_codegen350:timed_kernel"), 
E   (The other workers' errors are in this exception's `raised`, and on stderr.)
1 failed
~~~

## Why

The change puts c_wqkv at FIRST_AT in src/plan.py, over b_wqkv and, in each partition, the first 1536 bytes of b_wo. In src/stream_order.py SP waits for bo_pe 3 before g.qkv; src/bertb/oproj.py raises that count after the second group of b_wo products. The changed kernel passed. With only that wait removed, worker 1 raised RaceCondition: the w_v load into c_wqkv against PE instruction #980, a read of b_wo, while the load was synchronized with PE only through #941. The runs do not isolate the other changes.

To carry away: a load into bytes that PE had read as another tile held where SP first waited for a count raised after the last such read, and failed where that wait was removed and the rest covered only earlier PE instructions.

Read before the verdict: src/plan.py:1-60, src/bertb/plan.py:1-32, src/common/stream.py:1-14, src/codegen350/load.py:1-21, src/bertb/load.py:1-30, src/schedule.py:1-80, src/ditxl/plan.py:1-53, src/ditxl/mod.py:1-80, src/ditxl/qkv.py:1-63, src/common/attn.py:1-80, src/bertb/oproj.py:1-39, src/codegen350/keys.py:1-34.
